# Will this change to a Trainium2 kernel pass its check?

The kernel runs 3 model parts in a row (whispe, codegen350, persimmon) on the 8 cores of one Trainium2 chip. It is written with Tile and Bass and kept as a source tree under src/, which a build step joins into one file. The check builds it, runs it in the instruction-level simulator with the race detector on, and compares the outputs with a reference. The source before the change passes.

## The change

~~~diff
--- a/src/codegen350/order.py
+++ b/src/codegen350/order.py
@@ -23,6 +23,8 @@
     before_out.send(K, 1)
     ffn.up(K, 1, 0)
     ffn.gelu(K, 1, 0)
+    for k in (2, 3):
+        fuse.chunk(K, k)
     K.pe.wait_ge(K.sem.rr, 4)
     K.pe.wait_ge(K.sem.ve, 2)
     scores.score_half(K, HEADS, 3, 1, 0)
--- a/src/common/scores.py
+++ b/src/common/scores.py
@@ -26,7 +26,7 @@
     q0, out = 256 * b + 128 * T, m.bank(A.score_banks[h], 2)
     K.pe.wait_ge(*(gate or (S.mx, u - 1)))
     for k0, k1 in ((0, 512), (512, A.keys)):
-        ins = K.pe.matmul(out[:, k0:k1], lhsT=m.qn[heads(h), q0 : q0 + 128], rhs=m.kn[heads(h), k0:k1], start=True, stop=True)
+        ins = K.pe.matmul(out[:, k0:k1], lhsT=m.qa[:, h, q0 : q0 + 128], rhs=m.ka[:, h, k0:k1], start=True, stop=True)
     ins.then_inc(S.sc, 1)
     K.dve.wait_ge(S.sc, u - 3)
     i = 2 * h + T
--- a/src/persimmon/loads.py
+++ b/src/persimmon/loads.py
@@ -1,7 +1,7 @@
 from src.common.kit import row
 from src.common.stream import gated
 from src.persimmon.config import DOWN
-BEHIND = {1: "r_h1", 5: "r_h2", 9: "r_h4", 29: "r_h5"}
+BEHIND = {0: "r_h1", 4: "r_h4", 29: "r_h5"}
 def loads(K):
     S, m, w = K.sem, K.mem, lambda n: K.ins["persimmon_" + n]
     wu = w("w_up").rearrange("(f j p u) n -> p (f j) u n", f=2, j=4, u=2)
--- a/src/whispe/order.py
+++ b/src/whispe/order.py
@@ -37,11 +37,13 @@
     K.pe.wait_ge(K.sem.hevv, 4)
     first_scores.part(K, 1)
     K.pe.wait_ge(K.sem.qe, 9)
+    K.pe.wait_ge(K.sem.aug, 12)
     scores.score_unit(K, HEADS, 1, 1, 0, 0, (K.sem.hev, 20))
     scores.score_unit(K, HEADS, 1, 1, 0, 1, (K.sem.mp, 3))
+    consts.warm(K, 4, 5)
     scores.maxima_row(K, HEADS, 0, 0)
     vectors.later_vectors(K)
-    K.pe.wait_ge(K.sem.aug, 12)
+    consts.warm(K, 7, 5)
 def stats(K, b):
     for i in (2 * b, 2 * b + 1):
         norm_in.stats(K, i)
@@ -108,8 +110,6 @@
         ffn.up(K, 1, m)
         if m == 0:
             quadnorm.turn(K, 2, 2)
-        if m % 2:
-            fuse.chunk(K, m // 2)
     tables.widen(K)
     ffn.down_first(K, 1)
     out.add(K, 0)
@@ -126,7 +126,7 @@
         if m == 1:
             quadnorm.turn(K, 3, 0)
         if m % 2:
-            fuse.chunk(K, 2 + m // 2)
+            fuse.chunk(K, m // 2)
     ffn.down_first(K, 2)
     out.add(K, 1)
     next_norm.read(K, 1)
~~~

## Review

The diff moves fuse.chunk calls, changes score operands to qa and ka, alters BEHIND in persimmon loads, and moves a wait on aug in whispe/order.py. What order do the PE instructions in src/whispe/order.py have around the first of these hunks, and which modules supply fuse, consts and first_scores?

~~~text
$ cat -n src/whispe/order.py | sed -n '1,80p'
1	from src.codegen350 import norm as next_norm
2	from src.codegen350 import tables
3	from src.common import consts, exchange, quadnorm, scores, softmax, vectors
4	from src.persimmon import fuse
5	from src.whispe import ffn, first_scores, norm_in, oproj, out, qkv
6	from src.whispe.config import HEADS
7	def heads(K):
8	    K.act.preload_act_table_set("exp_and_others")
9	    keep_columns = vectors.first_columns(K)
10	    consts.warm(K, 44, 6)
11	    stats(K, 0)
12	    for i in (0, 1):
13	        norm_in.normalize(K, i)
14	        norm_in.turn(K, i)
15	    keep_columns()
16	    consts.warm(K, 12, 6)
17	    stats(K, 1)
18	    norm_in.gain(K, 0)
19	    for i in (2, 3):
20	        norm_in.normalize(K, i)
21	        norm_in.turn(K, i)
22	    stats(K, 2)
23	    qkv.project(K, 0)
24	    norm_in.gain(K, 1)
25	    keep(K, 0)
26	    for i in (4, 5):
27	        norm_in.normalize(K, i)
28	        norm_in.turn(K, i)
29	    qkv.project(K, 1)
30	    norm_in.gain(K, 2)
31	    keep(K, 1)
32	    qkv.project_qk(K, 2)
33	    first_scores.part(K, 0)
34	    qkv.project_v(K, 2)
35	    keep(K, 2)
36	    exchange.hello(K)
37	    K.pe.wait_ge(K.sem.hevv, 4)
38	    first_scores.part(K, 1)
39	    K.pe.wait_ge(K.sem.qe, 9)
40	    scores.score_unit(K, HEADS, 1, 1, 0, 0, (K.sem.hev, 20))
41	    scores.score_unit(K, HEADS, 1, 1, 0, 1, (K.sem.mp, 3))
42	    scores.maxima_row(K, HEADS, 0, 0)
43	    vectors.later_vectors(K)
44	    K.pe.wait_ge(K.sem.aug, 12)
45	def stats(K, b):
46	    for i in (2 * b, 2 * b + 1):
47	        norm_in.stats(K, i)
48	def keep(K, b):
49	    for x in range(3):
50	        qkv.keep(K, b, x)
51	def rounds(K):
52	    unit = lambda r, T, h: scores.score_unit(K, HEADS, r, r, T, h)
53	    between = {
54	        0: lambda: unit(1, 1, 0),
55	        1: lambda: unit(1, 1, 1),
56	        2: lambda: unit(2, 0, 0),
57	        3: lambda: (K.pe.wait_ge(K.sem.colv, 2), scores.maxima_row(K, HEADS, 1, 1, bank=7)),
58	        5: lambda: unit(2, 0, 1),
59	        6: lambda: unit(2, 1, 0),
60	        7: lambda: unit(2, 1, 1),
61	        9: lambda: oproj.turn(K, 0),
62	        10: lambda: (scores.maxima_row(K, HEADS, 2, 2), vectors.quad_tables(K)),
63	        11: lambda: oproj.project(K, 0),
64	        15: lambda: (quadnorm.combine(K, 0), oproj.finish(K, 0)),
65	    }
66	    piece = lambda n: softmax.piece(K, HEADS, n // 6, n // 6, n % 6)
67	    values = lambda n: softmax.values(K, HEADS, n // 6, n // 6, n % 6)
68	    piece(0)
69	    piece(1)
70	    for n in range(18):
71	        first = n and n % 6 == 0
72	        if not first:
73	            values(n)
74	        if n % 6 == 5:
75	            if n == 5:
76	                exchange.wait_hello(K)
77	            oproj.deal_mix(K, n // 6)
78	        ahead = n not in (10, 11)
79	        if ahead and n < 16:
80	            piece(n + 2)
~~~

The lines gave the PE order: aug 12 is waited at line 44 in the present tree, after score_unit at lines 40 and 41. The qa and ka tiles of the diff and the aug semaphore matter next. Where are qa, ka, qn, kn and aug declared, written, read and incremented across src?

~~~text
$ grep -rnE '\b(qa|ka|qn|kn|aug)\b' src
src/common/arena.py:42:    ("qn", [128, 768], BF), ("kn", [128, 768], BF), ("qa", [128, 2, 768], BF), ("ka", [128, 2, 768], BF), ("v", [128, 6, 2, 65], BF),
src/common/consts.py:23:    for t, eng in ((m.ka, nc.gpsimd), (m.qa, nc.vector)):
src/common/consts.py:25:    nc.gpsimd.memset(m.ka[64:65, :, :], 1.0)
src/common/scores.py:12:            ins = K.pe.matmul(out[h][:, k0:k1], lhsT=m.qn[heads(h), q0 : q0 + 128], rhs=m.kn[heads(h), k0:k1], start=True, stop=not A.causal or k1 < top)
src/common/scores.py:29:        ins = K.pe.matmul(out[:, k0:k1], lhsT=m.qn[heads(h), q0 : q0 + 128], rhs=m.kn[heads(h), k0:k1], start=True, stop=True)
src/common/scores.py:44:    K.act.copy(out=m.qa[64:65, :, block(b)], in_=out.rearrange("o (h q) -> o h q", h=2)).then_inc(S.mq, 1)
src/common/sems.py:4:    q qe aug
src/common/softmax.py:13:        ins = K.pe.matmul(bank[:, at : 256 * h + 256], lhsT=m.ka[:, h, 128 * k : 128 * k + 128], rhs=m.qa[:, h, 256 * b + f : 256 * b + 256], start=True, stop=not diagonal)
src/whispe/order.py:44:    K.pe.wait_ge(K.sem.aug, 12)
src/whispe/first_scores.py:14:                m.bank(BANKS[T][h])[:, 0 : k1 - k0], lhsT=m.qn[heads(h), 128 * T : 128 * T + 128], rhs=m.kn[heads(h), k0:k1], start=True, stop=True
src/whispe/qkv.py:40:    dst, apart = ((m.qn, m.qa), (m.kn, m.ka))[x]
src/whispe/qkv.py:51:        K.pool.tensor_copy(out=apart[0:64, h, block(b)], in_=dst[heads(h), block(b)]).then_inc(S.aug, 1)
src/persimmon/norm.py:7:    K.pool.wait_ge(K.sem.aug, 20)
src/codegen350/tables.py:6:    K.pool.wait_ge(S.aug, AUG0)
src/codegen350/qkv.py:40:        K.pool.wait_ge(S.aug, AUG0 + 4)
src/codegen350/qkv.py:51:        K.dve.tensor_tensor(out=(m.qn, m.kn)[x][:, block(b)], in0=m.turn_1[:, x, :], in1=m.turn_2[:, x, :], op=ALU.add).then_inc(S.rr, 1)
src/codegen350/qkv.py:53:    for x, (src, dst) in enumerate(((m.qn, m.qa), (m.kn, m.ka))):
src/codegen350/qkv.py:56:            K.pool.tensor_copy(out=dst[0:64, h, block(b)], in_=src[heads(h), block(b)]).then_inc(S.aug, 1)
src/codegen350/qkv.py:69:    K.pe.wait_ge(K.sem.aug, AUG0 + 8)
~~~

Besides the score operands, the diff changes BEHIND in src/persimmon/loads.py and the place of fuse.chunk. Where across src are BEHIND, r_h1, r_h2, r_h4, r_h5 and fuse.chunk named?

~~~text
$ grep -rnE 'BEHIND|r_h[0-9]|fuse\b|def chunk|h_[0-9]|def warm|consts\.warm' src
src/common/stream.py:21:def chunked(t):
src/common/consts.py:38:def warm(K, n, bank):
src/common/sems.py:19:    r_h0 r_h1 r_h2 r_h3 r_h4 r_h5
src/common/heads.py:9:    def chunks(self, b):
src/whispe/order.py:4:from src.persimmon import fuse
src/whispe/order.py:10:    consts.warm(K, 44, 6)
src/whispe/order.py:16:    consts.warm(K, 12, 6)
src/whispe/order.py:112:            fuse.chunk(K, m // 2)
src/whispe/order.py:121:    fuse.columns(K)
src/whispe/order.py:129:            fuse.chunk(K, 2 + m // 2)
src/persimmon/fuse.py:5:def chunk(K, c):
src/persimmon/order.py:4:from src.persimmon import ffn, fuse, out
src/persimmon/order.py:6:    fuse.bias_rows(K)
src/persimmon/order.py:7:    fuse.bias_sum(K)
src/persimmon/order.py:8:    consts.warm(K, 24, 0)
src/persimmon/loads.py:4:BEHIND = {1: "r_h1", 5: "r_h2", 9: "r_h4", 29: "r_h5"}
src/persimmon/loads.py:17:    return gated(K, out, BEHIND)
src/codegen350/order.py:4:from src.persimmon import fuse
src/codegen350/order.py:59:        fuse.chunk(K, k)
src/codegen350/order.py:79:        fuse.chunk(K, k)
src/codegen350/loads.py:2:BEHIND = {4: "r_mix0", 9: "r_h0"}
src/codegen350/loads.py:12:    return gated(K, out, BEHIND)
~~~

Two greps showed qa and ka written by memsets at src/common/consts.py:23-25, by copies at src/whispe/qkv.py:51 and by a copy to row 64 at src/common/scores.py:44; fuse.chunk sits at src/persimmon/fuse.py:5. Hazards: qa row 64, aug order, PSUM bank 5 under consts.warm, r_h gates, fuse.chunk order. How do scores.py lines use qa, banks and sc?

~~~text
$ cat -n src/common/scores.py | sed -n '1,50p'
1	from src.common.kit import ALU, AX, BF, block, heads
2	def score_half(K, A, r, b, T, banks=None, after=None):
3	    S, m, banks = K.sem, K.mem, banks or A.score_banks
4	    q0 = 256 * b + 128 * T
5	    top = q0 + 128 if A.causal else A.keys
6	    out = [m.bank(banks[h], 2 if A.keys > 512 else 1) for h in range(2)]
7	    K.pe.wait_ge(S.mx, 4 * r + 2 * T if after is None else after)
8	    spans = [(k, min(top, k + 512)) for k in range(0, top, 512)]
9	    for k0, k1 in spans:
10	        for h in range(2):
11	            last = not A.causal and k1 == top
12	            ins = K.pe.matmul(out[h][:, k0:k1], lhsT=m.qn[heads(h), q0 : q0 + 128], rhs=m.kn[heads(h), k0:k1], start=True, stop=not A.causal or k1 < top)
13	            if last:
14	                ins.then_inc(S.sc, 1)
15	    if A.causal:
16	        for h in range(2):
17	            K.pe.matmul(out[h][:, q0:top], lhsT=m.ident[:], rhs=m.mask_qk[:], start=False, stop=True).then_inc(S.sc, 1)
18	    K.dve.wait_ge(S.sc, 4 * r + 2 * T - 2)
19	    width = 1024 if A.keys > 512 else 512
20	    step = (banks[1] - banks[0]) * 512 // width
21	    first = banks[0] * 512 // width
22	    both = m.psum[:].rearrange("q (x k) -> q x k", k=width)[:, first : first + step + 1 : step, 0:top]
23	    K.dve.tensor_reduce(out=m.mcol[:, r % 2, T::2], in_=both, axis=AX.X, op=ALU.max, negate=True).then_inc(S.mx, 2)
24	def score_unit(K, A, r, b, T, h, gate=None):
25	    S, m, u = K.sem, K.mem, 4 * r + 2 * T + h
26	    q0, out = 256 * b + 128 * T, m.bank(A.score_banks[h], 2)
27	    K.pe.wait_ge(*(gate or (S.mx, u - 1)))
28	    for k0, k1 in ((0, 512), (512, A.keys)):
29	        ins = K.pe.matmul(out[:, k0:k1], lhsT=m.qn[heads(h), q0 : q0 + 128], rhs=m.kn[heads(h), k0:k1], start=True, stop=True)
30	    ins.then_inc(S.sc, 1)
31	    K.dve.wait_ge(S.sc, u - 3)
32	    i = 2 * h + T
33	    K.dve.tensor_reduce(out=m.mcol[:, r % 2, i : i + 1], in_=out[:, 0 : A.keys], axis=AX.X, op=ALU.max, negate=True).then_inc(S.mx, 1)
34	def maxima_row(K, A, r, b, bank=None):
35	    S, m, n = K.sem, K.mem, A.piece0[r]
36	    out = m.bank(4 + n % 2 if bank is None else bank).bitcast(BF)[64:65, 0:512]
37	    K.pe.wait_ge(S.mx, 4 * r + 4)
38	    if n >= 2 and bank is None:
39	        K.pe.wait_ge(S.ex, n - 1)
40	    for i in range(4):
41	        ins = K.pe.transpose(out[:, 128 * i : 128 * i + 128], m.mcol[:, r % 2, i : i + 1], m.ident[:])
42	    ins.then_inc(S.mr, 1)
43	    K.act.wait_ge(S.mr, r + 1)
44	    K.act.copy(out=m.qa[64:65, :, block(b)], in_=out.rearrange("o (h q) -> o h q", h=2)).then_inc(S.mq, 1)
~~~

The earlier grep put def warm at src/common/consts.py:38 and the memsets of qa and ka at lines 23-25, while the diff adds two warm runs on bank 5. Which bank bytes does warm write, with which operands, and which rows of qa and ka are zeroed?

~~~text
$ cat -n src/common/consts.py | sed -n '1,50p'
1	from src.common.kit import ALU, AX, BF, F32, row, rows_of
2	def units(K):
3	    nc, m = K.nc, K.mem
4	    nc.gpsimd.memset(m.ident[:], 1.0)
5	    nc.gpsimd.affine_select(out=m.ident[:], in_=m.ident[:], pattern=[[-1, 128]], compare_op=ALU.is_equal, fill=0.0, base=0, channel_multiplier=1)
6	    nc.vector.memset(m.ones[:], 1.0)
7	    nc.vector.memset(m.half[:], -0.5)
8	    nc.vector.memset(m.sel[:], 0.0)
9	    nc.vector.tensor_reduce(out=m.s16[:], in_=m.ident[:].rearrange("k (r p) -> k p r", r=8), axis=AX.X, op=ALU.add)
10	    for T in range(2):
11	        nc.vector.tensor_copy(out=m.sel[:, T, 16 * T : 16 * T + 16], in_=m.s16[:])
12	    nc.vector.tensor_reduce(out=m.s32[:], in_=m.ident[:].rearrange("k (j t) -> k t j", j=4), axis=AX.X, op=ALU.add)
13	    for j in range(4):
14	        nc.vector.tensor_scalar(out=m.quad[:, j, :], in0=m.s32[:], scalar1=0.25, scalar2=None, op0=ALU.mult)
15	def masks(K):
16	    nc, m = K.nc, K.mem
17	    for mask, sign in ((m.mask_qk, 1), (m.mask_kq, -1)):
18	        nc.gpsimd.memset(mask[:], 0.0)
19	        nc.gpsimd.affine_select(out=mask[:], in_=mask[:], pattern=[[-sign, 128]], compare_op=ALU.is_ge, fill=-(2.0**100), base=0, channel_multiplier=sign)
20	    pairs, unit = (t[:].rearrange("k (i e) -> k i e", e=2) for t in (m.swap, m.ident))
21	    nc.vector.tensor_scalar(out=pairs[:, :, 0], in0=unit[:, :, 1], scalar1=-1.0, scalar2=None, op0=ALU.mult)
22	    nc.vector.tensor_copy(out=pairs[:, :, 1], in_=unit[:, :, 0])
23	    for t, eng in ((m.ka, nc.gpsimd), (m.qa, nc.vector)):
24	        eng.memset(t[64:128].rearrange("p h t -> p (h t)").bitcast(F32), 0.0)
25	    nc.gpsimd.memset(m.ka[64:65, :, :], 1.0)
26	    nc.gpsimd.memset(m.v[:, :, :, 64:65], 1.0)
27	    for a in range(4):
28	        rows = rows_of(a)
29	        unit = m.ident[rows, 32 * a : 32 * a + 4][0:4].unsqueeze(2).broadcast_to([4, 4, 32])
30	        nc.gpsimd.tensor_copy(out=m.spread[rows][0:4].rearrange("p (j t) -> p j t", j=4), in_=unit)
31	def first_vectors(K):
32	    nc, m, w = K.nc, K.mem, lambda n: K.ins["whispe_" + n]
33	    for at, n in ((0, "g_a"), (4, "b_a")):
34	        nc.scalar.dma_start(out=m.veca[at : at + 4, :], in_=w(n).rearrange("(j c) -> j c", j=4))
35	    nc.scalar.dma_start(out=m.veca[8:9, 0:128], in_=row(w("b_q")))
36	    nc.scalar.dma_start(out=m.veca[8:9, 128:256], in_=row(w("b_k")))
37	    nc.scalar.dma_start(out=m.bv1[:], in_=row(w("b_v")))
38	def warm(K, n, bank):
39	    for _ in range(n):
40	        K.pe.matmul(K.mem.bank(bank)[:, 0:128], lhsT=K.mem.ident[:], rhs=K.mem.ident[:], start=True, stop=True)
~~~

Earlier the grep listed r_h names in BEHIND of src/persimmon/loads.py:4 and src/common/sems.py:19, with gated called in two loads files. Where are bank 5, score_banks, BANKS and bank calls across src, so that the users of bank 5 near the new warm runs can be identified?

~~~text
$ grep -rnE 'BANKS|_banks|\.bank\(|bank=' src
src/common/consts.py:40:        K.pe.matmul(K.mem.bank(bank)[:, 0:128], lhsT=K.mem.ident[:], rhs=K.mem.ident[:], start=True, stop=True)
src/common/vectors.py:17:    out = K.mem.bank(7).bitcast(BF)
src/common/vectors.py:33:        K.pe.matmul(m.bank(a)[:, 0:256], lhsT=m.spread[rows_of(a)][0:4], rhs=m.vecq[rows_of(a)][0:4], start=True, stop=True).then_inc(S.tp4, 1)
src/common/vectors.py:36:        K.act.copy(out=m.tableq[:, a : a + 2, :], in_=m.bank(a, 2).rearrange("p (a c) -> p a c", a=2)[:, :, 0:256]).then_inc(S.tq4, 1)
src/common/fold.py:4:    S, m, out = K.sem, K.mem, K.mem.bank(6)[:, 0:256]
src/common/fold.py:19:    K.dve.tensor_tensor(out=m.y[:, f, :], in0=m.bank(6)[:, 0:256], in1=residual, op=ALU.add).then_inc(S.yq, 1)
src/common/quadnorm.py:5:    return K.mem.bank(7 if q in (0, 2) else 6)
src/common/ffn.py:4:    return K.mem.bank(t % 4 // 2)[:, 256 * (t % 2) : 256 * (t % 2) + 256]
src/common/ffn.py:22:            K.mem.bank(2 + d % 4), lhsT=l[:, 128 * T : 128 * T + 128], rhs=r[:, 512 * n : 512 * n + 512],
src/common/ffn.py:33:    (K.act.copy if T == 0 else K.dve.tensor_copy)(out=dst, in_=K.mem.bank(2 + d % 4)).then_inc((S.ea, S.ev)[T], 1)
src/common/scores.py:3:    S, m, banks = K.sem, K.mem, banks or A.score_banks
src/common/scores.py:6:    out = [m.bank(banks[h], 2 if A.keys > 512 else 1) for h in range(2)]
src/common/scores.py:26:    q0, out = 256 * b + 128 * T, m.bank(A.score_banks[h], 2)
src/common/scores.py:34:def maxima_row(K, A, r, b, bank=None):
src/common/scores.py:36:    out = m.bank(4 + n % 2 if bank is None else bank).bitcast(BF)[64:65, 0:512]
src/common/softmax.py:5:    bank = m.bank(4 + n % 2)
src/common/softmax.py:24:    bank = m.bank(A.mix_bank)
src/common/softmax.py:41:    rows = m.bank(A.mix_bank)[:, 0:260].rearrange("q (g c) -> q g c", g=4)
src/common/heads.py:7:    score_banks: tuple
src/whispe/config.py:4:HEADS = Attention(keys=768, causal=False, piece0={0: 0, 1: 6, 2: 12}, score_banks=(0, 2), mix_bank=6)
src/whispe/norm_in.py:23:    return K.mem.bank(2 * (b % 2), 2).bitcast(BF).rearrange("p (c t) -> p c t", c=8)
src/whispe/order.py:57:        3: lambda: (K.pe.wait_ge(K.sem.colv, 2), scores.maxima_row(K, HEADS, 1, 1, bank=7)),
src/whispe/first_scores.py:2:BANKS = ((2, 3), (5, 7))
src/whispe/first_scores.py:14:                m.bank(BANKS[T][h])[:, 0 : k1 - k0], lhsT=m.qn[heads(h), 128 * T : 128 * T + 128], rhs=m.kn[heads(h), k0:k1], start=True, stop=True
src/whispe/first_scores.py:19:        a, b = BANKS[T]
src/whispe/qkv.py:6:    return K.mem.bank(4 + b % 2)
src/whispe/qkv.py:8:    return K.mem.bank(6 + b % 2)[:, 0:256]
src/persimmon/fuse.py:35:                    m.bank(n)[32 * g : 32 * g + 32], lhsT=m.bcol[:, c, :], rhs=m.wu3[:, c, 512 * n : 512 * n + 512], start=s == 0, stop=s == 3
src/persimmon/fuse.py:40:        K.act.copy(out=m.brow[:, 512 * n : 512 * n + 512], in_=m.bank(n)).then_inc(S.be, 1)
src/persimmon/fuse.py:42:    S, m, out = K.sem, K.mem, K.mem.bank(7)[:, 0:8]
src/persimmon/out.py:8:    S, m, out = K.sem, K.mem, K.mem.bank(6 + n % 2)[:, 0:128]
src/codegen350/config.py:6:HEADS = Attention(keys=512, causal=True, piece0={3: 18, 4: 22}, score_banks=(2, 3), mix_bank=7)
src/codegen350/tables.py:17:    out = m.bank(7).bitcast(BF)
src/codegen350/order.py:50:    scores.maxima_row(K, HEADS, 4, 0, bank=0)
src/codegen350/ffn.py:21:    out = m.bank(HEADS.mix_bank).bitcast(BF)[:, 640:896]
src/codegen350/qkv.py:15:    outs = (m.bank(2)[:, 0:256], m.bank(2)[:, 256:512], m.bank(3)[:, 0:256])
src/codegen350/qkv.py:30:        K.act.copy(out=m.turn_q[:, x, :], in_=m.bank(2)[:, 256 * x : 256 * x + 256]).then_inc(S.rq, 1)
src/codegen350/qkv.py:32:    K.act.copy(out=m.turn_v[:], in_=m.bank(3)[:, 0:256]).then_inc(S.vt, 1)
src/codegen350/qkv.py:44:        K.pe.matmul(m.bank(4 + x)[:, 0:256], lhsT=m.swap[:], rhs=m.turn_q[:, x, :], start=True, stop=True).then_inc(S.sw, 1)
src/codegen350/qkv.py:48:        K.dve.tensor_tensor(out=m.turn_1[:, x, :], in0=m.bank(4 + x)[:, 0:256], in1=m.sin[:, block(b)], op=ALU.mult).then_inc(S.r1, 1)
(41 lines in all)
~~~

The grep showed bank 5 used by first_scores for T=1 (src/whispe/first_scores.py:2), by qkv bank 4 + b % 2 and by softmax; warm writes bank 5 with no wait of its own at src/common/consts.py:38-40. Which engine reads bank 5 in first_scores, and does any PE wait before the first new warm cover that read?

~~~text
$ cat -n src/whispe/first_scores.py | sed -n '1,26p'
1	from src.common.kit import ALU, AX, heads
2	BANKS = ((2, 3), (5, 7))
3	def part(K, part):
4	    S, m = K.sem, K.mem
5	    k0, k1 = ((0, 512), (512, 768))[part]
6	    K.pe.wait_ge(S.qe, (6, 8)[part])
7	    if part == 0:
8	        K.pe.wait_ge(S.hev, 16)
9	    for T in range(2):
10	        if part:
11	            K.pe.wait_ge(S.mp, T + 1)
12	        for h in range(2):
13	            ins = K.pe.matmul(
14	                m.bank(BANKS[T][h])[:, 0 : k1 - k0], lhsT=m.qn[heads(h), 128 * T : 128 * T + 128], rhs=m.kn[heads(h), k0:k1], start=True, stop=True
15	            )
16	        ins.then_inc(S.sc0, 1)
17	    for T in range(2):
18	        K.dve.wait_ge(S.sc0, 2 * part + T + 1)
19	        a, b = BANKS[T]
20	        both = m.psum[:].rearrange("q (x k) -> q x k", k=512)[:, a : b + 1 : b - a, 0 : k1 - k0]
21	        out = m.mcol[:, 0, T::2] if part else m.mpart[:, T]
22	        K.dve.tensor_reduce(out=out, in_=both, axis=AX.X, op=ALU.max, negate=True).then_inc(S.mp, 1)
23	    if part:
24	        K.dve.wait_ge(S.mp, 4)
25	        cols = m.mcol[:, 0, :].rearrange("q (h T) -> q T h", h=2)
26	        K.dve.tensor_tensor(out=cols, in0=cols, in1=m.mpart[:], op=ALU.min).then_inc(S.mx, 4)
~~~

The earlier grep put the aug increment at src/whispe/qkv.py:51 and the bank 4 and 5 use at line 6 there. How many aug increments does whispe make by the third keep, what do its Pool copies wait for, and what orders qe, which precedes the score units?

~~~text
$ cat -n src/whispe/qkv.py | sed -n '1,60p'
1	from src.common.kit import ACT, block, halves_first, heads
2	from src.common.stream import landed
3	from src.whispe.config import load
4	from src.whispe.norm_in import wait_chunk
5	def bank_qk(K, b):
6	    return K.mem.bank(4 + b % 2)
7	def bank_v(K, b):
8	    return K.mem.bank(6 + b % 2)[:, 0:256]
9	def project(K, b):
10	    project_qk(K, b)
11	    project_v(K, b)
12	def project_qk(K, b):
13	    S, m, o = K.sem, K.mem, bank_qk(K, b)
14	    if b == 2:
15	        K.pe.wait_ge(S.qe, 3)
16	    for x, (w, name) in enumerate(((m.wq1, "wq"), (m.wk1, "wk"))):
17	        K.pe.wait_ge(*landed(K, load(name)))
18	        for c in range(8):
19	            if x == 0:
20	                wait_chunk(K, b, c)
21	            ins = K.pe.matmul(o[:, 256 * x : 256 * x + 256], lhsT=w[:, c, :], rhs=m.h1[:, c, block(b)], start=c == 0, stop=c == 7)
22	        ins.then_inc(S.q, 1)
23	def project_v(K, b):
24	    S, m = K.sem, K.mem
25	    K.pe.wait_ge(*landed(K, load("wv")))
26	    if b == 1:
27	        K.pe.wait_ge(S.colv, 1)
28	    for T in range(2):
29	        out, at = bank_v(K, b)[:, 128 * T : 128 * T + 128], 256 * b + 128 * T
30	        K.pe.matmul(out, lhsT=m.ones[0:1, 0:128], rhs=m.bv1[:], start=True, stop=False)
31	        for c in range(8):
32	            ins = K.pe.matmul(out, lhsT=m.h1[:, c, at : at + 128], rhs=m.wv1[:, c, :], start=False, stop=c == 7)
33	    ins.then_inc(S.q, 1)
34	def keep(K, b, x):
35	    S, m = K.sem, K.mem
36	    K.act.wait_ge(S.q, 3 * b + max(x + 1, 2))
37	    if x == 2:
38	        K.act.copy(out=m.v[:, 2 * b : 2 * b + 2, :, 0:64], in_=bank_v(K, b).rearrange("p (T h c) -> p T h c", T=2, h=2)).then_inc(S.qe, 1)
39	        return
40	    dst, apart = ((m.qn, m.qa), (m.kn, m.ka))[x]
41	    bias = m.cola[:, 2 + x, 8:9]
42	    out = dst[:, block(b)]
43	    src = bank_qk(K, b)[:, 256 * x : 256 * x + 256]
44	    if x == 0:
45	        out, src = halves_first(out), src.rearrange("q (s T p) -> q s T p", s=8, T=2)
46	    K.act.activation(out=out, in_=src, func=ACT.Identity, bias=bias).then_inc(S.qe, 1)
47	    if b == 0:
48	        K.pool.wait_ge(S.pw1, 6)
49	    K.pool.wait_ge(S.qe, 3 * b + x + 1)
50	    for h in range(2):
51	        K.pool.tensor_copy(out=apart[0:64, h, block(b)], in_=dst[heads(h), block(b)]).then_inc(S.aug, 1)
~~~

Line 41 of src/whispe/order.py gives score_unit the pair (K.sem.mp, 3) for h=1, and scores.py:27 takes such a gate in place of mx. Which lines across src increment or wait on mp, mx and sc, and can a PE wait before the first warm be tied to the DVE reads of bank 5?

~~~text
$ grep -rnE '\b(mp|mx|sc|hev|hevv|qe)\b' src
src/common/vectors.py:31:    K.pe.wait_ge(S.mx, 12)
src/common/scores.py:7:    K.pe.wait_ge(S.mx, 4 * r + 2 * T if after is None else after)
src/common/scores.py:14:                ins.then_inc(S.sc, 1)
src/common/scores.py:17:            K.pe.matmul(out[h][:, q0:top], lhsT=m.ident[:], rhs=m.mask_qk[:], start=False, stop=True).then_inc(S.sc, 1)
src/common/scores.py:18:    K.dve.wait_ge(S.sc, 4 * r + 2 * T - 2)
src/common/scores.py:23:    K.dve.tensor_reduce(out=m.mcol[:, r % 2, T::2], in_=both, axis=AX.X, op=ALU.max, negate=True).then_inc(S.mx, 2)
src/common/scores.py:27:    K.pe.wait_ge(*(gate or (S.mx, u - 1)))
src/common/scores.py:30:    ins.then_inc(S.sc, 1)
src/common/scores.py:31:    K.dve.wait_ge(S.sc, u - 3)
src/common/scores.py:33:    K.dve.tensor_reduce(out=m.mcol[:, r % 2, i : i + 1], in_=out[:, 0 : A.keys], axis=AX.X, op=ALU.max, negate=True).then_inc(S.mx, 1)
src/common/scores.py:37:    K.pe.wait_ge(S.mx, 4 * r + 4)
src/common/sems.py:3:    st pw1 nrm tr hev hevv
src/common/sems.py:4:    q qe aug
src/common/sems.py:5:    sc sc0 mx mp mr mq s2 ex av rs mix
src/whispe/norm_in.py:28:        K.pe.wait_ge(S.hev, 8)
src/whispe/norm_in.py:45:            K.dve.tensor_scalar(out=out, in0=src, scalar1=g, scalar2=bias, op0=ALU.mult, op1=ALU.add).then_inc(S.hevv, 1)
src/whispe/norm_in.py:47:            K.act.activation(out=out, in_=src, func=ACT.Identity, scale=g, bias=bias).then_inc(S.hev, 1)
src/whispe/norm_in.py:50:        K.pe.wait_ge(K.sem.hev, 8 * b + c + 1)
src/whispe/norm_in.py:52:        K.pe.wait_ge(K.sem.hevv, c - 3)
src/whispe/norm_in.py:54:        K.pe.wait_ge(K.sem.hev, 16 + c + 1)
src/whispe/order.py:37:    K.pe.wait_ge(K.sem.hevv, 4)
src/whispe/order.py:39:    K.pe.wait_ge(K.sem.qe, 9)
src/whispe/order.py:40:    scores.score_unit(K, HEADS, 1, 1, 0, 0, (K.sem.hev, 20))
src/whispe/order.py:41:    scores.score_unit(K, HEADS, 1, 1, 0, 1, (K.sem.mp, 3))
src/whispe/first_scores.py:6:    K.pe.wait_ge(S.qe, (6, 8)[part])
src/whispe/first_scores.py:8:        K.pe.wait_ge(S.hev, 16)
src/whispe/first_scores.py:11:            K.pe.wait_ge(S.mp, T + 1)
src/whispe/first_scores.py:22:        K.dve.tensor_reduce(out=out, in_=both, axis=AX.X, op=ALU.max, negate=True).then_inc(S.mp, 1)
src/whispe/first_scores.py:24:        K.dve.wait_ge(S.mp, 4)
src/whispe/first_scores.py:26:        K.dve.tensor_tensor(out=cols, in0=cols, in1=m.mpart[:], op=ALU.min).then_inc(S.mx, 4)
src/whispe/qkv.py:15:        K.pe.wait_ge(S.qe, 3)
src/whispe/qkv.py:38:        K.act.copy(out=m.v[:, 2 * b : 2 * b + 2, :, 0:64], in_=bank_v(K, b).rearrange("p (T h c) -> p T h c", T=2, h=2)).then_inc(S.qe, 1)
src/whispe/qkv.py:46:    K.act.activation(out=out, in_=src, func=ACT.Identity, bias=bias).then_inc(S.qe, 1)
src/whispe/qkv.py:49:    K.pool.wait_ge(S.qe, 3 * b + x + 1)
~~~

Bank 5: PE waits reach only mp 3, while the T=1 read of banks 5 and 7 signals mp 4 (first_scores.py:17-22), and qe 9, aug 12 and hev 20 do not come from DVE. Still open are r_h gates and fuse.chunk. Where would the calls for chunks 2 and 3 stand in src/codegen350/order.py?

~~~text
$ cat -n src/codegen350/order.py | sed -n '1,80p'
1	from src.codegen350 import ffn, out, qkv
2	from src.codegen350.config import HEADS
3	from src.common import exchange, quadnorm, scores, softmax
4	from src.persimmon import fuse
5	from src.persimmon import norm as next_norm
6	from src.whispe import order as before
7	from src.whispe import out as before_out
8	def layer(K):
9	    qkv.project(K, 0, range(1))
10	    quadnorm.turn(K, 4, 1)
11	    qkv.project(K, 0, range(1, 3))
12	    qkv.take(K, 0)
13	    qkv.rotate(K, 0)
14	    qkv.turn_values(K, 0)
15	    ffn.up(K, 0, 0)
16	    ffn.gelu(K, 0, 0)
17	    K.pool.wait_ge(*quadnorm.arrived(K, 4))
18	    before.deal(K, 2)
19	    K.pe.wait_ge(K.sem.rq, 2)
20	    K.pe.wait_ge(K.sem.ve, 1)
21	    heads(K, 1)
22	    before_out.send(K, 0)
23	    before_out.send(K, 1)
24	    ffn.up(K, 1, 0)
25	    ffn.gelu(K, 1, 0)
26	    K.pe.wait_ge(K.sem.rr, 4)
27	    K.pe.wait_ge(K.sem.ve, 2)
28	    scores.score_half(K, HEADS, 3, 1, 0)
29	    ffn.up(K, 1, 1)
30	    ffn.gelu(K, 1, 1)
31	    K.act.preload_act_table_set("exp_and_others")
32	    scores.score_half(K, HEADS, 3, 1, 1)
33	    ffn.up(K, 0, 1, tiles=(0,))
34	    scores.maxima_row(K, HEADS, 3, 1)
35	    ffn.up(K, 0, 1, tiles=(1,))
36	    qkv.wait_heads(K)
37	    softmax.piece(K, HEADS, 3, 1, 0)
38	    softmax.piece(K, HEADS, 3, 1, 1)
39	    K.pe.wait_ge(K.sem.ge, 18)
40	    K.pe.wait_ge(K.sem.hs, 5)
41	    scores.score_half(K, HEADS, 4, 0, 0, banks=(0, 6))
42	    softmax.piece(K, HEADS, 3, 1, 2)
43	    softmax.values(K, HEADS, 3, 1, 0)
44	    softmax.piece(K, HEADS, 3, 1, 3)
45	    softmax.values(K, HEADS, 3, 1, 1)
46	    scores.score_half(K, HEADS, 4, 0, 1, banks=(0, 6))
47	    softmax.values(K, HEADS, 3, 1, 2)
48	    softmax.values(K, HEADS, 3, 1, 3)
49	    ffn.mixed(K, 1)
50	    scores.maxima_row(K, HEADS, 4, 0, bank=0)
51	    ffn.down_first(K, 1, range(1))
52	    ffn.turn_mix(K, 1)
53	    ffn.down_first(K, 1, range(1, 2))
54	    softmax.piece(K, HEADS, 4, 0, 0)
55	    softmax.piece(K, HEADS, 4, 0, 1)
56	    pieces(K, 1)
57	    before_out.add(K, 2)
58	    for k in (4, 5):
59	        fuse.chunk(K, k)
60	    K.pool.wait_ge(K.sem.r_p[3][1], exchange.HERE)
61	    before_out.send(K, 2)
62	    softmax.values(K, HEADS, 4, 0, 0)
63	    softmax.values(K, HEADS, 4, 0, 1)
64	    ffn.mixed(K, 0)
65	    ffn.gelu(K, 0, 1)
66	    ffn.down_first(K, 0, range(1))
67	    out.add(K, 1)
68	    next_norm.read(K)
69	    ffn.down_first(K, 0, range(1, 2))
70	    ffn.turn_mix(K, 0)
71	    quadnorm.combine(K, 5)
72	    next_norm.finish(K)
73	    for T in range(2):
74	        ffn.down(K, 0, 0, T)
75	    quadnorm.turn(K, 5, 2)
76	    for T in range(2):
77	        ffn.down(K, 0, 1, T)
78	    for k in (6, 7):
79	        fuse.chunk(K, k)
80	    K.pool.wait_ge(*quadnorm.arrived(K, 5))
~~~

The fuse.chunk hazard stays open: the diff shows chunks 2 and 3 added in src/codegen350/order.py and removed from src/whispe/order.py. The grep put def chunk at src/persimmon/fuse.py:5. Which loads does a chunk wait for, and does the chunk count or bank depend on the place where it is emitted?

~~~text
$ cat -n src/persimmon/fuse.py | sed -n '1,44p'
1	from src.common.kit import ACT, ALU
2	from src.common.stream import landed
3	from src.persimmon.config import load
4	GAIN, BIAS, UP = 8, 16, 4
5	def chunk(K, c):
6	    S, m = K.sem, K.mem
7	    j, u = divmod(c, 2)
8	    K.act.wait_ge(*landed(K, load(f"wu{8 + c}")))
9	    if c >= 2:
10	        K.act.wait_ge(S.fu, c - 1)
11	    tmp = m.tmp3[:, c % 2, :]
12	    K.act.activation(out=tmp, in_=m.wu3[:, 8 + c, :], func=ACT.Copy, scale=m.colb[:, u, GAIN + 4 + j : GAIN + 5 + j]).then_inc(S.fa, 1)
13	    K.dve.wait_ge(*landed(K, load(f"wu{c}")))
14	    if c == 0:
15	        K.dve.wait_ge(S.zp, 3)
16	    K.dve.wait_ge(S.fa, c + 1)
17	    g0 = m.colb[:, u, GAIN + j : GAIN + j + 1]
18	    K.dve.scalar_tensor_tensor(out=m.w3[:, c, :], in0=m.wu3[:, c, :], scalar=g0, in1=tmp, op0=ALU.mult, op1=ALU.add).then_inc(S.fu, 1)
19	def columns(K):
20	    m = K.mem
21	    src = m.colb[:, 0:2, BIAS : BIAS + 8].rearrange("p u r -> p r u").unsqueeze(3).broadcast_to([128, 8, 2, 32])
22	    K.dve.tensor_copy(out=m.bcol[:].rearrange("p (r u) x -> p r u x", u=2), in_=src).then_inc(K.sem.bc, 1)
23	def bias_rows(K):
24	    S, m = K.sem, K.mem
25	    K.pe.wait_ge(S.bc, 1)
26	    K.pe.wait_ge(S.mq, 5)
27	    K.pe.wait_ge(S.ge, 20)
28	    for n in range(2):
29	        for s in range(4):
30	            for g in range(4):
31	                c = 4 * s + g
32	                if n == 0:
33	                    K.pe.wait_ge(*landed(K, load(f"wu{c}")))
34	                ins = K.pe.matmul(
35	                    m.bank(n)[32 * g : 32 * g + 32], lhsT=m.bcol[:, c, :], rhs=m.wu3[:, c, 512 * n : 512 * n + 512], start=s == 0, stop=s == 3
36	                )
37	        ins.then_inc(S.br, 1)
38	    for n in range(2):
39	        K.act.wait_ge(S.br, n + 1)
40	        K.act.copy(out=m.brow[:, 512 * n : 512 * n + 512], in_=m.bank(n)).then_inc(S.be, 1)
41	def bias_sum(K):
42	    S, m, out = K.sem, K.mem, K.mem.bank(7)[:, 0:8]
43	    K.pe.wait_ge(S.be, 2)
44	    for t in range(8):
~~~

The grep showed the gates only by name at src/persimmon/loads.py:4, handed to gated at line 17. Which lines of src show the order of the persimmon loads, the wait that gated makes, and the increments of the r_ semaphores, so that a gate on r_h4 at load 4 can be weighed against chunks 2 and 3?

~~~text
$ grep -rnE 'r_h|"r_|r_%|gated|out\[|out\.append|out \+=|yield|landed\(|persimmon_|def landed|wait_ge\(getattr|getattr\(' src
src/main.py:14:    spec |= {"persimmon_w_up": (None, ALL), "persimmon_b_up": (ALL,), "persimmon_w_down": (ALL, None)}
src/main.py:16:def tile_stack_whispe_codegen350_persimmon_kernel(tc, ins, outs):
src/common/outputs.py:2:def landed_rows(K, eng, folds, got):
src/common/stream.py:13:def gated(K, loads, behind):
src/common/stream.py:15:        loads[at] = (*loads[at], (getattr(K.sem, name), HERE))
src/common/stream.py:17:def landed(K, k):
src/common/vectors.py:8:    for n in ("whispe_b_up", "codegen350_b_up", "persimmon_b_up", "persimmon_g_m", "persimmon_b_m"):
src/common/vectors.py:20:        ins = K.pe.transpose(out[:, 32 * v : 32 * v + n], part, K.mem.ident[0:n, 0:n])
src/common/vectors.py:22:    return out[:, 0:128].rearrange("p (v r) -> p v r", v=4)[:, :, 0:n]
src/common/fold.py:9:        K.pe.matmul(out[rows_of(j)], lhsT=m.ones[at : at + 1, 0:32], rhs=m.bd12[at : at + 1, quarter(j)], start=True, stop=False)
src/common/fold.py:14:                t = K.pe.matmul(out[rows_of(j)], lhsT=m.sel[:, T, :], rhs=m.pe[:, slot, T, quarter(j)], start=False, stop=T == 1)
src/common/quadnorm.py:44:        t = K.pe.transpose(out[:, 128 * u : 128 * u + 128], m.hq[:, q % 2, u:256:2], m.ident[:])
src/common/quadnorm.py:49:    gather(K, m.every[:, slot], m.hT[:, q, :], S.r_h[q])
src/common/quadnorm.py:55:    return K.sem.r_h[q], HERE
src/common/scores.py:12:            ins = K.pe.matmul(out[h][:, k0:k1], lhsT=m.qn[heads(h), q0 : q0 + 128], rhs=m.kn[heads(h), k0:k1], start=True, stop=not A.causal or k1 < top)
src/common/scores.py:17:            K.pe.matmul(out[h][:, q0:top], lhsT=m.ident[:], rhs=m.mask_qk[:], start=False, stop=True).then_inc(S.sc, 1)
src/common/scores.py:29:        ins = K.pe.matmul(out[:, k0:k1], lhsT=m.qn[heads(h), q0 : q0 + 128], rhs=m.kn[heads(h), k0:k1], start=True, stop=True)
src/common/scores.py:33:    K.dve.tensor_reduce(out=m.mcol[:, r % 2, i : i + 1], in_=out[:, 0 : A.keys], axis=AX.X, op=ALU.max, negate=True).then_inc(S.mx, 1)
src/common/scores.py:41:        ins = K.pe.transpose(out[:, 128 * i : 128 * i + 128], m.mcol[:, r % 2, i : i + 1], m.ident[:])
src/common/sems.py:19:    r_h0 r_h1 r_h2 r_h3 r_h4 r_h5
src/common/sems.py:33:        self.got2 = [getattr(self, f"got2{n}") for n in range(4)]
src/common/sems.py:34:        self.r_mix = [getattr(self, f"r_mix{b}") for b in range(3)]
src/common/sems.py:35:        self.r_h = [getattr(self, f"r_h{q}") for q in range(6)]
src/common/sems.py:36:        self.r_p = [[getattr(self, f"r_p{f}{n}") for n in range(2)] for f in range(5)]
src/common/sems.py:37:        self.r_l = [getattr(self, f"r_l{n}") for n in range(4)]
src/common/sems.py:39:        self.r_y = [getattr(self, f"r_y{f}") for f in range(5)]
src/common/sems.py:40:        self.r_z = [getattr(self, f"r_z{n}") for n in range(4)]
src/whispe/norm_in.py:7:    K.dve.wait_ge(*landed(K, load(f"x{i}")))
src/whispe/ffn.py:9:            K.pe.wait_ge(*landed(K, load("wu0")))
src/whispe/ffn.py:10:            K.pe.wait_ge(*landed(K, load("wu1")))
src/whispe/ffn.py:24:        K.pe.wait_ge(*landed(K, load("wd0")))
src/whispe/ffn.py:32:            K.pe.wait_ge(*landed(K, load("wd1")))
src/whispe/qkv.py:17:        K.pe.wait_ge(*landed(K, load(name)))
src/whispe/qkv.py:25:    K.pe.wait_ge(*landed(K, load("wv")))
src/whispe/oproj.py:23:        ins = K.pe.transpose(out[:, 32 * s : 32 * s + 32], m.mixg[:, b, s, :], m.ident[0:32, 0:32])
src/whispe/oproj.py:31:            K.dve.wait_ge(*landed(K, load(f"xq{j}")))
src/whispe/oproj.py:34:        K.pe.matmul(out[rows_of(j)], lhsT=m.ones[0:1, 0:32], rhs=m.bo1[0:1, quarter(j)], start=True, stop=False)
src/whispe/oproj.py:37:            K.pe.wait_ge(*landed(K, load(f"wo{s // 2}")))
src/whispe/oproj.py:39:            ins = K.pe.matmul(out[rows_of(j)], lhsT=m.mixgT[:, b % 2, s, :], rhs=m.wo1[:, s, quarter(j)], start=False, stop=s == 7)
src/persimmon/fuse.py:8:    K.act.wait_ge(*landed(K, load(f"wu{8 + c}")))
(71 lines in all)
~~~

The lines showed chunks wait by landed for wu{c} and wu{8+c} (fuse.py:8, 13) and quadnorm.turn 4 at codegen350/order.py:10, ahead of the new chunk place. They did not show the list order of the loads, so that hazard stays open. Bank 5 is decided by read lines: does the check report the race between warm and the DVE read?

## Verdict

1. The change puts consts.warm(K, 4, 5) after two score units, takes score_unit operands from qa and ka, moves the aug 12 wait, regates persimmon loads and moves fuse chunks.
2. first_scores.part(K, 1) writes banks 5 and 7 for T=1 on PE (first_scores.py:2, 13-16). DVE reads columns 0:256 of both there (lines 17-22) and signals the fourth mp increment.
3. Before, PE reached maxima_row next, whose wait mx 4 (scores.py:37) follows that read through first_scores.py:24-26.
4. Now warm writes columns 0:128 of bank 5 with no wait (consts.py:38-40). PE has waited for mp 3, which covers the T=0 read of banks 2 and 3. qe 9 and aug 12 come from ACT and Pool keeps (qkv.py:38-51), emitted before part 1, and hev 20 from ACT (norm_in.py:47). None follows the fourth mp increment. The write and the read are unordered: a data race. The second warm stands behind mx 4 and is safe.
5. Score operands: ka row 64 is 1, qa rows 64-127 start at 0 (consts.py:23-25), and maxima_row(0, 0) writes block 0, not the block 1 read; aug 12 covers rows 0-63. Their values likely hold.
6. Load gates: chunks 2 and 3 stand after quadnorm.turn 4 (codegen350/order.py:10), so a gate on r_h4 likely cannot block. The load list was not read: open, weighed below step 4.

Forecast: data race.

## The check

~~~text
tile_stack_whispe_codegen350_persimmon.py: 40 modules, 1480 lines
E   concourse.bass_interp.WorkerRaceCondition: Worker process crashed during simulation: 1 (exit code 1), 2 (exit code 1), 3 (exit code 1), 4 (exit code 1), 5 (exit code 1), 6 (exit code 1), 7 (exit code 1), 8 (exit code 1)
E   Worker 1 raised bass_rust.PsumBankConflict: PSUM bank conflict (core 0): DVE READ(banks) and the earlier PE WRITE(banks) both use PSUM bank 5, partitions 0-31, and nothing orders them: the earlier instruction is PE instruction #225 and engine DVE is only synchronized with PE instructions through #218. Two engines may not access one 2048-byte PSUM bank within the same 32-partition quadrant at the same time, reads included and whether or not their bytes overlap (here partitions 0-127 on PE and 0-127 on DVE): the bank is one single-ported RAM per partition and the hardware does not arbitrate. On trn2 the NEFF runs to completion and NRT reports TRAINIUM_NC_ERROR_TYPE_PSUM_COLLISION (NRT_EXEC_COMPLETED_WITH_ERR, code 1004), a colliding read can return corrupted data and a colliding Activation or DVE write is mostly dropped; measured for every pairing of a PE write, an Activation read or write and a DVE read or write in one block, clean across quadrants and across banks. Order the two with a semaphore wait, or put them on different banks. (neuron-cc's scheduler fences such pairs, in a 
E   Prior Instruction I-810 :  PE Matmult out=[dt.float32@banks_set+2560:[[4096, 128], [1, 128]]] in=[dt.bfloat16@timed_kernel/ident_122_set:[[128, 128], [1, 128]], dt.bfloat16@timed_kernel/ident_122_set:[[128, 128], [1, 128]]] start_tensor_calc=True stop_tensor_calc=True tile_size=(128, 128) tile_position=(0, 0)  layer=timed_kernel
E   Current Instruction I-793 : DVE TensorReduce wait:S[sc0]>=4 out=[dt.bfloat16@timed_kernel/mcol_152_set+1:[[8, 128], [2, 2]]] in=[dt.float32@banks_set+2560:[[4096, 128], [1024, 2], [1, 256]]] op=AluOpType.max axis=AxisListType.X negate=True  update:S[mp]++1 layer=timed_kernel
E   Prior WRITE AP: PhysicalAccessPattern(ap=[[4096, 128], [1, 128]], offset=2560, dtype=dt.float32, dynamic_ap_info=None, memref='banks', memsetref='banks_set', shape_register=None, bass_ap=None)
E   Current READ AP: PhysicalAccessPattern(ap=[[4096, 128], [1024, 2], [1, 256]], offset=2560, dtype=dt.float32, dynamic_ap_info=None, memref='banks', memsetref='banks_set', shape_register=None, bass_ap=None)
E   Prior Instruction Traceback:
E     File "test_sim_stack_whispe_codegen350_persimmon.py", line 1161, in test_tile_stack_whispe_codegen350_persimmon
E       _rtest()
E     File "test_sim_stack_whispe_codegen350_persimmon.py", line 867, in test_tile_stack_whispe_codegen350_persimmon
E       _ret = tile_stack_whispe_codegen350_persimmon_kernel(tc, ins, outs)
E     File "src/main.py:24, in tile_stack_whispe_codegen350_persimmon_kernel
E       schedule__layers(K)
E     File "src/schedule.py:45, in schedule__layers
E       whispe_order__heads(K)
E     File "src/whispe/order.py:43, in whispe_order__heads
E       common_consts__warm(K, 4, 5)
E     File "src/common/consts.py:40, in common_consts__warm
E       K.pe.matmul(K.mem.bank(bank)[:, 0:128], lhsT=K.mem.ident[:], rhs=K.mem.ident[:], start=True, stop=True)
E   Current Instruction Traceback:
E     File "test_sim_stack_whispe_codegen350_persimmon.py", line 1161, in test_tile_stack_whispe_codegen350_persimmon
E       _rtest()
E     File "test_sim_stack_whispe_codegen350_persimmon.py", line 867, in test_tile_stack_whispe_codegen350_persimmon
E       _ret = tile_stack_whispe_codegen350_persimmon_kernel(tc, ins, outs)
E     File "src/main.py:24, in tile_stack_whispe_codegen350_persimmon_kernel
E       schedule__layers(K)
E     File "src/schedule.py:45, in schedule__layers
E       whispe_order__heads(K)
E     File "src/whispe/order.py:38, in whispe_order__heads
E       whispe_first_scores__part(K, 1)
E     File "src/whispe/first_scores.py:22, in whispe_first_scores__part
E       K.dve.tensor_reduce(out=out, in_=both, axis=common_kit__AX.X, op=common_kit__ALU.max, negate=True).then_inc(S.mp, 1)
E   (The other workers' errors are in this exception's `raised`, and on stderr.)
1 failed
~~~

## Finding the cause

The check reported the unordered pair on bank 5: the warm matmul of src/whispe/order.py:43 against the DVE reduce of first_scores.py:22. A cure is a bank whose readers PE has already awaited. Which calls across src still name a bank or psum by number, including bank 4, before line 43 of src/whispe/order.py?

~~~text
$ grep -rnE 'm\.psum|mem\.psum|mem\.bank\(|bank_qk|bank_v' src
src/schedule.py:42:    done = {(S.got0, 1): [K.y0[:, :]], (S.got0b, 1): [K.y0b[:, :]], (S.got1, 1): [K.y1[:, :]], **{(S.got2[n], 1): [K.y2[n][:, :]] for n in range(4)}, (S.fin, 2): [*(t[:] for t in m.placed), m.psum[:]]}
src/common/consts.py:40:        K.pe.matmul(K.mem.bank(bank)[:, 0:128], lhsT=K.mem.ident[:], rhs=K.mem.ident[:], start=True, stop=True)
src/common/vectors.py:17:    out = K.mem.bank(7).bitcast(BF)
src/common/fold.py:4:    S, m, out = K.sem, K.mem, K.mem.bank(6)[:, 0:256]
src/common/quadnorm.py:5:    return K.mem.bank(7 if q in (0, 2) else 6)
src/common/ffn.py:4:    return K.mem.bank(t % 4 // 2)[:, 256 * (t % 2) : 256 * (t % 2) + 256]
src/common/ffn.py:22:            K.mem.bank(2 + d % 4), lhsT=l[:, 128 * T : 128 * T + 128], rhs=r[:, 512 * n : 512 * n + 512],
src/common/ffn.py:33:    (K.act.copy if T == 0 else K.dve.tensor_copy)(out=dst, in_=K.mem.bank(2 + d % 4)).then_inc((S.ea, S.ev)[T], 1)
src/common/scores.py:22:    both = m.psum[:].rearrange("q (x k) -> q x k", k=width)[:, first : first + step + 1 : step, 0:top]
src/whispe/norm_in.py:23:    return K.mem.bank(2 * (b % 2), 2).bitcast(BF).rearrange("p (c t) -> p c t", c=8)
src/whispe/first_scores.py:20:        both = m.psum[:].rearrange("q (x k) -> q x k", k=512)[:, a : b + 1 : b - a, 0 : k1 - k0]
src/whispe/qkv.py:5:def bank_qk(K, b):
src/whispe/qkv.py:6:    return K.mem.bank(4 + b % 2)
src/whispe/qkv.py:7:def bank_v(K, b):
src/whispe/qkv.py:8:    return K.mem.bank(6 + b % 2)[:, 0:256]
src/whispe/qkv.py:13:    S, m, o = K.sem, K.mem, bank_qk(K, b)
src/whispe/qkv.py:29:        out, at = bank_v(K, b)[:, 128 * T : 128 * T + 128], 256 * b + 128 * T
src/whispe/qkv.py:38:        K.act.copy(out=m.v[:, 2 * b : 2 * b + 2, :, 0:64], in_=bank_v(K, b).rearrange("p (T h c) -> p T h c", T=2, h=2)).then_inc(S.qe, 1)
src/whispe/qkv.py:43:    src = bank_qk(K, b)[:, 256 * x : 256 * x + 256]
src/persimmon/fuse.py:42:    S, m, out = K.sem, K.mem, K.mem.bank(7)[:, 0:8]
src/persimmon/out.py:8:    S, m, out = K.sem, K.mem, K.mem.bank(6 + n % 2)[:, 0:128]
~~~

The load list was left unread earlier, and src/persimmon/loads.py:4 sets its gates by position. Which load stands at positions 0 to 9 of the list, so that the gates r_h1 at 0 and r_h4 at 4 can be set beside fuse.chunk?

~~~text
$ cat -n src/persimmon/loads.py | sed -n '1,17p'
1	from src.common.kit import row
2	from src.common.stream import gated
3	from src.persimmon.config import DOWN
4	BEHIND = {0: "r_h1", 4: "r_h4", 29: "r_h5"}
5	def loads(K):
6	    S, m, w = K.sem, K.mem, lambda n: K.ins["persimmon_" + n]
7	    wu = w("w_up").rearrange("(f j p u) n -> p (f j) u n", f=2, j=4, u=2)
8	    wd = w("w_down").rearrange("(k p) n -> p k n", p=128)
9	    out = [
10	        *[(m.wu3[:, c], wu[:, c // 2, c % 2]) for low in range(8) for c in (low, low + 8)],
11	        *[
12	            (m.wd3[:, k, cols], wd[:, k, cols], (S.fu, 8) if k < 2 else (S.q, 9) if k < 6 else (S.zp, 3))
13	            for k in DOWN for cols in (slice(0, 1024), slice(1024, 2048))
14	        ],
15	        (m.bd3[:], row(w("b_down")), (S.dn, 12)),
16	    ]
17	    return gated(K, out, BEHIND)
~~~

The diff moved fuse.chunk 0 and 1 to the later loop of src/whispe/order.py. What waits and calls stand around these loops?

~~~text
$ cat -n src/whispe/order.py | sed -n '80,140p'
80	        ahead = n not in (10, 11)
81	        if ahead and n < 16:
82	            piece(n + 2)
83	        between.get(n, lambda: None)()
84	        if n == 11:
85	            piece(12)
86	            piece(13)
87	        if first:
88	            values(n)
89	def blocks(K):
90	    quadnorm.turn(K, 0, 0)
91	    oproj.turn(K, 1)
92	    oproj.project(K, 1)
93	    K.pe.wait_ge(K.sem.tq4, 2)
94	    for m in range(4):
95	        ffn.up(K, 0, m)
96	        if m == 0:
97	            quadnorm.combine(K, 1)
98	            oproj.finish(K, 1)
99	        if m == 2:
100	            quadnorm.turn(K, 1, 1)
101	            oproj.turn(K, 2)
102	        if m == 3:
103	            oproj.project(K, 2)
104	    ffn.down_first(K, 0)
105	    quadnorm.combine(K, 2)
106	    oproj.finish(K, 2)
107	    pieces(K, 0)
108	    deal(K, 0)
109	    for m in range(4):
110	        ffn.up(K, 1, m)
111	        if m == 0:
112	            quadnorm.turn(K, 2, 2)
113	    tables.widen(K)
114	    ffn.down_first(K, 1)
115	    out.add(K, 0)
116	    next_norm.read(K, 0)
117	    pieces(K, 1)
118	    deal(K, 1)
119	    quadnorm.combine(K, 3)
120	    next_norm.finish(K, 0)
121	    fuse.columns(K)
122	    for m in range(4):
123	        ffn.up(K, 2, m)
124	        if m == 0:
125	            tables.turn(K)
126	        if m == 1:
127	            quadnorm.turn(K, 3, 0)
128	        if m % 2:
129	            fuse.chunk(K, m // 2)
130	    ffn.down_first(K, 2)
131	    out.add(K, 1)
132	    next_norm.read(K, 1)
133	    pieces(K, 2)
134	    quadnorm.combine(K, 4)
135	    next_norm.finish(K, 1)
136	def pieces(K, b):
137	    for n, T in ffn.PIECES:
138	        ffn.down(K, b, n, T)
139	def deal(K, b):
140	    for n in range(2):
~~~

The grep showed out = bank 7 at src/common/vectors.py:17, and the second warm run comes after later_vectors on bank 5. What do lines 1 to 40 of vectors.py wait for, and do they leave any bank 4 or 5 reader outstanding?

~~~text
$ cat -n src/common/vectors.py | sed -n '1,60p'
1	from src.common.kit import BF, row, rows_of
2	LANDED = 14 * 16
3	def small_loads(K):
4	    m, ins = K.mem, K.ins
5	    quads = ("whispe_g_m", "whispe_b_m", "codegen350_g_a", "codegen350_b_a")
6	    loads = [(m.vecq[rows_of(a)][0:4], ins[n].rearrange("(j c) -> j c", j=4)) for a, n in enumerate(quads)]
7	    at = 0
8	    for n in ("whispe_b_up", "codegen350_b_up", "persimmon_b_up", "persimmon_g_m", "persimmon_b_m"):
9	        src = ins[n].rearrange("(r c) -> r c", c=256)
10	        loads.append((m.vecb[at : at + src.shape[0]], src))
11	        at += src.shape[0]
12	    loads += [(m.bo1[:], row(ins["whispe_b_o"])), (m.bd12[0:1], row(ins["whispe_b_down"])), (m.bd12[32:33], row(ins["codegen350_b_down"]))]
13	    loads += [(t[:], ins["codegen350_" + n].rearrange("(i p) f -> p i f", p=128)) for t, n in ((m.rcos, "cos"), (m.rsin, "sin"))]
14	    for dst, src in loads:
15	        K.sp.dma_start(out=dst, in_=src).then_inc(K.sem.small, 16)
16	def columns(K, raw, n):
17	    out = K.mem.bank(7).bitcast(BF)
18	    for v in range(4):
19	        part = raw[:, v:256:2] if v < 2 else raw[:, 128 * (v - 2) : 128 * (v - 1)]
20	        ins = K.pe.transpose(out[:, 32 * v : 32 * v + n], part, K.mem.ident[0:n, 0:n])
21	    ins.then_inc(K.sem.col, 1)
22	    return out[:, 0:128].rearrange("p (v r) -> p v r", v=4)[:, :, 0:n]
23	def first_columns(K):
24	    src = columns(K, K.mem.veca, 9)
25	    def keep():
26	        K.dve.wait_ge(K.sem.col, 1)
27	        K.dve.tensor_copy(out=K.mem.cola[:], in_=src).then_inc(K.sem.colv, 1)
28	    return keep
29	def quad_tables(K):
30	    S, m = K.sem, K.mem
31	    K.pe.wait_ge(S.mx, 12)
32	    for a in range(4):
33	        K.pe.matmul(m.bank(a)[:, 0:256], lhsT=m.spread[rows_of(a)][0:4], rhs=m.vecq[rows_of(a)][0:4], start=True, stop=True).then_inc(S.tp4, 1)
34	    for a in (0, 2):
35	        K.act.wait_ge(S.tp4, a + 2)
36	        K.act.copy(out=m.tableq[:, a : a + 2, :], in_=m.bank(a, 2).rearrange("p (a c) -> p a c", a=2)[:, :, 0:256]).then_inc(S.tq4, 1)
37	def later_vectors(K):
38	    K.pe.wait_ge(K.sem.small, LANDED)
39	    src = columns(K, K.mem.vecb, 24)
40	    K.dve.wait_ge(K.sem.col, 2)
41	    K.dve.tensor_copy(out=K.mem.colb[:], in_=src).then_inc(K.sem.colv, 1)
~~~

Vectors.py showed no bank but 7 in later_vectors, and loads.py put wu0, wu8, wu1, wu9 at positions 0 to 3, those of chunks 0 and 1. Bank 4 was last read by the ACT keeps of qkv b=2 (qkv.py:6, 37-46), which qe 9 covers. Does the kernel pass with the first warm on bank 4?

The message names the warm matmul of src/whispe/order.py:43, a PE write to bank 5, and the DVE reduce of first_scores.py:22, which waits sc0 4 and reads banks 5 and 7 for T=1 of part 1. PE has waited for mp no further than 3 before line 43, so it knows the T=0 reduce is done but not the T=1 reduce, which makes mp 4. In the old order the next PE instruction stood behind mx 4, which follows mp 4. The added line consts.warm(K, 4, 5) set it off. Bank 4 has its last reader in the ACT keeps of qkv b=2, which make qe 7 and 8, and PE waits qe 9 at line 39, so the four warm matmuls can run there without a new wait.

~~~diff
--- a/src/whispe/order.py
+++ b/src/whispe/order.py
@@ -40,7 +40,7 @@
     K.pe.wait_ge(K.sem.aug, 12)
     scores.score_unit(K, HEADS, 1, 1, 0, 0, (K.sem.hev, 20))
     scores.score_unit(K, HEADS, 1, 1, 0, 1, (K.sem.mp, 3))
-    consts.warm(K, 4, 5)
+    consts.warm(K, 4, 4)
     scores.maxima_row(K, HEADS, 0, 0)
     vectors.later_vectors(K)
     consts.warm(K, 7, 5)
~~~

The bank 5 conflict should go away: the first warm run writes bank 4 behind qe 9, and the second writes bank 5 behind mx 4. The kernel likely passes, since each regated load opens no earlier than before and chunks 2 and 3 come after quadnorm.turn 4.

~~~text
tile_stack_whispe_codegen350_persimmon.py: 40 modules, 1480 lines
Relative error of output 0 in the simulator: 3.332e-03
Relative error of output 1 in the simulator: 4.742e-03
Relative error of output 2 in the simulator: 5.692e-03
1 passed
~~~

## Why

In src/whispe/order.py the change puts consts.warm(K, 4, 5) after the second score_unit. Its matmuls write PSUM bank 5, which the DVE reduce for T=1 of first_scores.part(K, 1) reads along with bank 7. That reduce makes the fourth mp increment, but PE had awaited mp only up to 3, which covers the T=0 reduce of banks 2 and 3. The first run stopped with PsumBankConflict, naming order.py:43 and first_scores.py:22. With only that warm moved to bank 4, whose earlier ACT reads qe 9 covers, the kernel passed.

In these runs, a PE write to bank 5 between part 1 and the mx 4 wait of maxima_row(K, HEADS, 0, 0) failed; the source before the change and the version that passed have no bank 5 write in that stretch.

Read before the verdict: src/whispe/order.py:1-80, src/common/scores.py:1-50, src/common/consts.py:1-50, src/whispe/first_scores.py:1-26, src/whispe/qkv.py:1-60, src/codegen350/order.py:1-80, src/persimmon/fuse.py:1-44.
